# Will this change to a Trainium2 kernel pass its check?

The kernel runs 3 model parts in a row (qformer, siglip, santa) on the 8 cores of one Trainium2 chip. It is written with Tile and Bass and kept as a source tree under src/, which a build step joins into one file. The check builds it, runs it in the instruction-level simulator with the race detector on, and compares the outputs with a reference. The source before the change passes.

## The change

~~~diff
--- a/src/qformer/layer.py
+++ b/src/qformer/layer.py
@@ -18,29 +18,26 @@
         s.hand(p.mix_give, (s.pe, s.pe.n))
     p.o.send(k, 0)
 def first_out(k, p):
-    with Section(k, "q_keys") as s:
-        turned = memory.turn(k, s, p, range(6))
-        inputs.turn_own(k, s, p, 3, k.stack2.turn(k, s, 4))
-        memory.keys(k, s, p, 0, 10, turned)
-        s.pe.wait(*turned.values())
     with Section(k, "q_out0") as s:
+        turned = memory.turn(k, s, p, range(5))
+        own = inputs.turn_own(k, s, p, 3, k.stack2.turn(k, s, 4))
+        s.pe.wait(*turned.values(), own)
         ps, a = p.o.fold(k, s, 0)
         marks = []
-        fill = [lambda s: memory.keys(k, s, p, 10, 13), lambda s: memory.keys(k, s, p, 13, 16)]
-        fill += [lambda s: marks.append(memory.keys(k, s, p, 16, 22)), lambda s: memory.keys_out(k, s, p, 1, marks[0])]
-        residual.close(k, s, p, ps, (a,), ("q_g_a", "q_b_a", None), fill)
-        memory.keys_out(k, s, p, 0, marks[0])
+        keys = lambda lo, hi: lambda s: marks.append(memory.keys(k, s, p, lo, hi, turned))
+        fill = [lambda s: turned.update(memory.turn(k, s, p, range(5, 6))), keys(0, 4), keys(4, 22)]
+        residual.close(k, s, p, ps, (a,), ("q_g_a", "q_b_a", None), [*fill, lambda s: memory.keys_out(k, s, p, 1, marks[-1])])
+        memory.keys_out(k, s, p, 0, marks[-1])
     p.x[0].send(k, lambda: k.x.within_pair("k", p.kT, p.k_give))
 def cross_queries(k, p):
     with Section(k, "q_cross_q") as s:
         memory.values(k, s, p, (0,))
         s.dve.wait(k.stack3.turn(k, s, 0))
         cross_attention.query_bias(k, s, p)
+        cross_attention.queries(k, s, p)
         memory.values(k, s, p, (1,))
         for give in p.v_give:
             s.hand(give, (s.act, s.act.n), (s.dve, s.dve.n))
-        cross_attention.queries(k, s, p)
-        warm(k, 2)
     k.x.within_pair("v", p.v, p.v_give)
 def cross_half(k, p):
     with Section(k, "q_cross") as s:
@@ -58,7 +55,7 @@
         ps, a = project(k, s, lambda c: p.w_co[:, c, :], lambda c: p.mix_got[:, c, :], 8, 6, 0)
         residual.close(k, s, p, ps, (a,), ("q_g_c", "q_b_c", "q_b_down"), [lambda s: warm(k, 1), lambda s: warm(k, 2)])
         p.b_up.make(k, s, lambda j, m: p.w_up[:, j, 128 * m : 128 * m + 128], 6, "q_b_c", [(0, 3, 128, "q_b_up", 0)], 4)
-        warm(k, 16)
+        warm(k, 15)
         k.nc.scalar.preload_act_table_set("gelu_apprx_tanh_and_others")
     p.x[1].send(k)
 def ffn(k, p):
@@ -70,7 +67,7 @@
     with Section(k, "q_down") as s:
         down(k, s, p.w_down, p.hid, [], p.y, 1, FF_BLOCKS, (6,))
         k.nc.scalar.preload_act_table_set("natural_log_exp_and_others")
-        warm(k, 19)
+        warm(k, 18)
     p.y.send(k, 1)
 def close(k, s, p):
     s.dve.touch(k.norm.near, p.r, p.y0T)
--- a/src/qformer/memory.py
+++ b/src/qformer/memory.py
@@ -9,16 +9,14 @@
     for g in groups:
         lo, hi = 2 * g, min(2 * g + 2, 11)
         nat, first = (p.mem_nat[0], 0) if hi <= 6 else (p.mem_nat[1], 6)
-        if g - len(TURN) in freed:
-            s.pe.wait(freed[g - len(TURN)])
+        if g == 4 and 0 in freed:
+            s.pe.wait(freed[0])
         views = [nat[:, t, 128 * (j - first) : 128 * (j - first) + 128] for j in range(lo, hi) for t in range(4)]
-        ps, ins = turn_blocks(k, views, TURN[g % len(TURN)], 128)
+        ps, ins = turn_blocks(k, views, TURN[g], 128)
         a = s.pe.did(ins)
-        line, copy = (s.act, k.nc.scalar.copy) if g in (1, 3) else (s.dve, k.nc.vector.tensor_copy)
+        line, copy = (s.act, k.nc.scalar.copy) if g % 2 else (s.dve, k.nc.vector.tensor_copy)
         line.wait(a)
         freed[g] = line.did(copy(p.memT[:, lo:hi, :].rearrange("p j (t r) -> p (j t) r", r=128), ps))
-        if g + len(TURN) not in groups:
-            s.hand(TURN[g % len(TURN)], freed[g])
     return freed
 def keys(k, s, p, lo, hi, turned={}):
     for i in range(lo, hi):
--- a/src/qformer/plan.py
+++ b/src/qformer/plan.py
@@ -2,9 +2,9 @@
 from src.common.attend import Rings
 from src.common.carry import Carried
 from src.common.halves import Gathered, Scattered
-SELF = Rings(rows=(0, 1), shifted=(2, 3), sums=(5,), outputs=(4,))
+SELF = Rings(rows=(0, 1), shifted=(2, 3), sums=(5,), outputs=(4, 6))
 CROSS = Rings(rows=(0, 1), shifted=(2, 3), sums=(5,), outputs=(4, 6))
-TURN = (7, 0, 1, 2)
+TURN = (7, 0, 1, 2, 7, 3)
 KEYS, VALUES = (6, 5), (4, 1)
 CUTS = (0, 6)
 class Plan:
--- a/src/santa/layer.py
+++ b/src/santa/layer.py
@@ -19,7 +19,7 @@
             s.pool.settle()
             s.pool.did(k.nc.gpsimd.memset(view, 0.0))
         projections.query_weights(k, s, p, 3)
-        warm(k, 5)
+        warm(k, 4)
 def new_weights(k, p):
     with Section(k, "t_new_weights") as s:
         projections.new_weights(k, s, p, 5)
--- a/src/siglip/residual.py
+++ b/src/siglip/residual.py
@@ -11,7 +11,7 @@
     fill = [lambda s: None, lambda s: warm(k, 3)]
     layer_norm(k, s, y0T[:], [ready], 6, 3, 32, EPS, None, 3, IN_CUTS, emit, fill)
     p.b_pack.make(k, s, lambda j, i: p.w_qkv[:, j, i, :], 9, "s_b_a", [(0, 4, 108, "s_pack", 0)], 5)
-    warm(k, 7)
+    warm(k, 4)
     for lo, hi in ((0, 6), (6, 9)):
         s.dve.did(nc.vector.tensor_tensor(p.xb[:, lo:hi, :], y0T[:, 0 : hi - lo, :], wide("s_b_o", 32, lo, hi), ALU.add))
 def middle(k, s, p, ps, ready):
@@ -25,5 +25,5 @@
     s.dve.did(nc.vector.tensor_tensor(p.xb[:], p.r[:], wide("s_b_down", 32), ALU.add))
     w = lambda j, m: p.w_up[:, j, 128 * m : min(128 * m + 128, FF + REST)]
     p.b_up.make(k, s, w, 9, "s_b_m", [(0, 4, 128, "s_b_up", 0), (4, 1, REST, "s_b_up_rest", 0)], 4)
-    warm(k, 10)
+    warm(k, 9)
 
~~~

## Review

The diff rewrites turn in src/qformer/memory.py, drops its hand of the TURN banks, and adds bank 3. This look reads that file: which banks, waits and hands do turn, keys, keys_out and values use?

~~~text
$ cat -n src/qformer/memory.py | sed -n '1,75p'
1	from concourse import mybir
2	from src.common.matmul import chain
3	from src.common.turn import turn_blocks
4	from src.qformer.plan import KEYS, TURN, VALUES
5	ALU = mybir.AluOpType
6	ACT = mybir.ActivationFunctionType
7	def turn(k, s, p, groups):
8	    freed = {}
9	    for g in groups:
10	        lo, hi = 2 * g, min(2 * g + 2, 11)
11	        nat, first = (p.mem_nat[0], 0) if hi <= 6 else (p.mem_nat[1], 6)
12	        if g - len(TURN) in freed:
13	            s.pe.wait(freed[g - len(TURN)])
14	        views = [nat[:, t, 128 * (j - first) : 128 * (j - first) + 128] for j in range(lo, hi) for t in range(4)]
15	        ps, ins = turn_blocks(k, views, TURN[g % len(TURN)], 128)
16	        a = s.pe.did(ins)
17	        line, copy = (s.act, k.nc.scalar.copy) if g in (1, 3) else (s.dve, k.nc.vector.tensor_copy)
18	        line.wait(a)
19	        freed[g] = line.did(copy(p.memT[:, lo:hi, :].rearrange("p j (t r) -> p (j t) r", r=128), ps))
20	        if g + len(TURN) not in groups:
21	            s.hand(TURN[g % len(TURN)], freed[g])
22	    return freed
23	def keys(k, s, p, lo, hi, turned={}):
24	    for i in range(lo, hi):
25	        j, h = divmod(i, 2)
26	        if i % 4 == 0 and i // 4 in turned:
27	            s.pe.wait(turned[i // 4])
28	        ins = k.nc.tensor.matmul(k.arena.bank(KEYS[h]), lhsT=p.w_ck[:, j, 64 * h : 64 * h + 128], rhs=p.memT[:, j, :], start=j == 0, stop=j == 10)
29	    return s.pe.did(ins)
30	def keys_out(k, s, p, h, ready):
31	    ps, bias, give = k.arena.bank(KEYS[h]), k.col(f"q_b_ck{h}"), p.k_give[h]
32	    line = (s.act, s.dve)[h]
33	    line.wait(ready)
34	    if h:
35	        a = line.did(k.nc.vector.tensor_scalar(give[:], ps, bias, None, ALU.add))
36	    else:
37	        a = line.did(k.nc.scalar.activation(give[:], ps, ACT.Identity, bias=bias))
38	    s.hand(KEYS[h], a)
39	    s.hand(give, a)
40	def values(k, s, p, banks):
41	    nc = k.nc
42	    for b in banks:
43	        bank = VALUES[b]
44	        ps = k.arena.bank(bank)[:, 0:384].rearrange("p (t c) -> p t c", c=192)
45	        for t in range(2):
46	            at = 128 * (2 * b + t)
47	            ins = chain(nc, ps[:, t, :], [(p.memT[:, j, at : at + 128], p.w_cv[:, j, :]) for j in range(11)])
48	        a = s.pe.did(ins)
49	        line, copy = (s.dve, nc.vector.tensor_copy) if b else (s.act, nc.scalar.copy)
50	        line.wait(a)
51	        for h in range(2):
52	            out = p.v_give[h][:, 256 * b : 256 * b + 256].rearrange("p (t c) -> p t c", c=128)
53	            a = line.did(copy(out, ps[:, :, 64 * h : 64 * h + 128]))
54	        s.hand(bank, a)
~~~

The file shows turn filling TURN banks, handing each after its last copy, and keys accumulating in KEYS banks with a wait through turned every fourth index. The diff rewrites first_out in src/qformer/layer.py. What stands before q_out0, and which later sections follow it?

~~~text
$ cat -n src/qformer/layer.py | sed -n '1,62p'
1	from concourse import mybir
2	from src.common.ffn import down, up
3	from src.common.lines import Section
4	from src.common.out_proj import project
5	from src.common.warm import warm
6	from src.qformer import cross_attention, inputs, memory, residual, self_attention
7	from src.qformer.config import FF_BLOCKS
8	ALU = mybir.AluOpType
9	def self_half(k, p):
10	    with Section(k, "q_in") as s:
11	        warm(k, 6)
12	        inputs.turn_x(k, s, p)
13	    with Section(k, "q_self") as s:
14	        work = self_attention.project(k, s, p)
15	        a = self_attention.run(k, s, p, work)
16	        warm(k, 3)
17	        down(k, s, p.w_o, p.mix_give[:].rearrange("p s t -> p (s t)").unsqueeze(1), [a], p.o, 0, (128,), (1, 3, 6))
18	        s.hand(p.mix_give, (s.pe, s.pe.n))
19	    p.o.send(k, 0)
20	def first_out(k, p):
21	    with Section(k, "q_keys") as s:
22	        turned = memory.turn(k, s, p, range(6))
23	        inputs.turn_own(k, s, p, 3, k.stack2.turn(k, s, 4))
24	        memory.keys(k, s, p, 0, 10, turned)
25	        s.pe.wait(*turned.values())
26	    with Section(k, "q_out0") as s:
27	        ps, a = p.o.fold(k, s, 0)
28	        marks = []
29	        fill = [lambda s: memory.keys(k, s, p, 10, 13), lambda s: memory.keys(k, s, p, 13, 16)]
30	        fill += [lambda s: marks.append(memory.keys(k, s, p, 16, 22)), lambda s: memory.keys_out(k, s, p, 1, marks[0])]
31	        residual.close(k, s, p, ps, (a,), ("q_g_a", "q_b_a", None), fill)
32	        memory.keys_out(k, s, p, 0, marks[0])
33	    p.x[0].send(k, lambda: k.x.within_pair("k", p.kT, p.k_give))
34	def cross_queries(k, p):
35	    with Section(k, "q_cross_q") as s:
36	        memory.values(k, s, p, (0,))
37	        s.dve.wait(k.stack3.turn(k, s, 0))
38	        cross_attention.query_bias(k, s, p)
39	        memory.values(k, s, p, (1,))
40	        for give in p.v_give:
41	            s.hand(give, (s.act, s.act.n), (s.dve, s.dve.n))
42	        cross_attention.queries(k, s, p)
43	        warm(k, 2)
44	    k.x.within_pair("v", p.v, p.v_give)
45	def cross_half(k, p):
46	    with Section(k, "q_cross") as s:
47	        s.act.touch(k.attn.pT, k.attn.recip)
48	        s.dve.touch(k.attn.diag, k.attn.maxes, p.mix_give)
49	        cross_attention.run(k, s, p)
50	        warm(k, 7)
51	    k.x.scatter("mix1", p.mix_got[:], p.mix_give[:])
52	def second_out(k, p):
53	    with Section(k, "q_out1") as s:
54	        s.dve.wait(p.b_co.make(k, s, lambda c, j: p.w_co[:, c, 128 * j : 128 * j + 128], 8, "q_b_cv", [(0, 6, 128, "q_b_co", 0)], 3))
55	        s.dve.did(k.nc.vector.tensor_tensor(p.xb[:], p.xb[:], p.b_co.wide(6, 32), ALU.add))
56	        s.dve.settle()
57	        k.stack4.turn(k, s, 5)
58	        ps, a = project(k, s, lambda c: p.w_co[:, c, :], lambda c: p.mix_got[:, c, :], 8, 6, 0)
59	        residual.close(k, s, p, ps, (a,), ("q_g_c", "q_b_c", "q_b_down"), [lambda s: warm(k, 1), lambda s: warm(k, 2)])
60	        p.b_up.make(k, s, lambda j, m: p.w_up[:, j, 128 * m : 128 * m + 128], 6, "q_b_c", [(0, 3, 128, "q_b_up", 0)], 4)
61	        warm(k, 16)
62	        k.nc.scalar.preload_act_table_set("gelu_apprx_tanh_and_others")
~~~

This file calls turn and keys; src/qformer/memory.py, printed above, shows turn copying groups into memT and handing TURN banks, and keys reading memT. The diff to this file moves the call of inputs.turn_own from q_keys to q_out0. Where are turn_own, turn_blocks, layer_norm, fold, hand and Section defined across src/?

~~~text
$ grep -rnE 'def (turn_own|turn_blocks|layer_norm|fold|hand|warm|close|turn|did|wait|settle|bank|touch)\(|class (Section|Line|Arena|Rings)' src
src/common/turn.py:2:def turn_blocks(k, views, bank, rows):
src/common/norm.py:16:def layer_norm(k, s, x, ready, own, twice, width, eps, gain, bank, cuts, emit, fill=()):
src/common/halves.py:30:    def fold(self, k, s, bank):
src/common/warm.py:5:def warm(k, n, cols=512):
src/common/arena.py:6:class Arena:
src/common/arena.py:28:    def bank(self, i, dtype=F32):
src/common/lines.py:2:class Line:
src/common/lines.py:5:    def did(self, ins):
src/common/lines.py:9:    def wait(self, *marks):
src/common/lines.py:12:    def touch(self, *places):
src/common/lines.py:17:    def settle(self):
src/common/lines.py:20:class Section:
src/common/lines.py:27:    def hand(self, tensor, *marks):
src/common/vectors.py:22:    def turn(self, k, s, bank):
src/common/exchange.py:54:    def close(self):
src/common/attend.py:7:class Rings:
src/qformer/layer.py:75:def close(k, s, p):
src/qformer/inputs.py:17:def turn_own(k, s, p, bank, vectors):
src/qformer/memory.py:7:def turn(k, s, p, groups):
src/qformer/residual.py:6:def close(k, s, p, ps, ready, names, fill=(), end=False):
src/santa/keys.py:5:def turn(k, s, p, banks, groups=range(4)):
src/siglip/layer.py:39:def close(k, s, p, group, bank):
~~~

The section q_keys precedes q_out0, which folds through bank 0 and passes fills to residual.close; q_cross_q and later sections follow. The grep put layer_norm at src/common/norm.py line 16. In which order does it run the fills, and which bank does it write?

~~~text
$ cat -n src/common/norm.py | sed -n '1,75p'
1	from concourse import mybir
2	from src.common.arena import BF, F32
3	from src.common.matmul import chain
4	ALU = mybir.AluOpType
5	ACT = mybir.ActivationFunctionType
6	class Norm:
7	    def __init__(self, put):
8	        self.cen, self.out, self.sq = put("n_cen", [128, 288], F32), put("n_out", [128, 288], F32), put("n_sq", [128, 288], BF)
9	        self.near, self.rstd = put("n_near", [128, 288], BF), put("n_rstd", [128, 32], F32)
10	def total(k, ps, xb, r):
11	    def make(view):
12	        out = r if view is None else view
13	        ins = k.nc.vector.tensor_tensor(out, ps, xb, ALU.add)
14	        return (out, ins) if view is None else ins
15	    return make
16	def layer_norm(k, s, x, ready, own, twice, width, eps, gain, bank, cuts, emit, fill=()):
17	    nc, norm = k.nc, k.norm
18	    counted = lambda j: (k.consts.twos if j < twice else k.consts.ones)[:]
19	    pe, act, dve, pool = s.pe, s.act, s.dve, s.pool
20	    n = own + twice
21	    view = lambda t, m: t[:, 0 : m * width].rearrange("p (j t) -> p j t", t=width)
22	    over = lambda ap, m: ap.unsqueeze(1).broadcast_to([128, m, width])
23	    cen, sq, out, rstd = view(norm.cen, own), view(norm.sq, own), view(norm.out, n), norm.rstd[:, 0:width]
24	    mean, var = (k.arena.bank(b)[:, 0:width] for b in (bank, bank + 1))
25	    fill, near = list(fill), x
26	    if isinstance(x, tuple):
27	        near, x = x
28	    elif callable(x):
29	        near, total = view(norm.near, own), x
30	        dve.wait(*ready)
31	        ready = [dve.did(total(near))]
32	        x, a = total(None)
33	        dve.wait(dve.did(a))
34	    if fill:
35	        fill.pop(0)(s)
36	    pe.wait(*ready)
37	    a = pe.did(chain(nc, mean, [(counted(j), near[:, j, :]) for j in range(own)]))
38	    dve.wait(a)
39	    centered = dve.did(nc.vector.scalar_tensor_tensor(cen, over(mean, own), -1.0 / (128 * n), x, ALU.mult, ALU.add))
40	    g = centered
41	    if gain:
42	        pool.wait(centered)
43	        g = pool.did(nc.gpsimd.tensor_tensor(out[:, 0:own, :], cen, gain(0, own), ALU.mult))
44	    if gain and twice:
45	        pool.settle()
46	        g = pool.did(nc.gpsimd.tensor_tensor(out[:, own:n, :], cen[:, 0:twice, :], gain(own, n), ALU.mult))
47	    dve.settle()
48	    a = dve.did(nc.vector.tensor_tensor(sq, cen, cen, ALU.mult))
49	    if fill:
50	        fill.pop(0)(s)
51	    pe.wait(a)
52	    a = pe.did(chain(nc, var, [(counted(j), sq[:, j, :]) for j in range(own)]))
53	    act.wait(a)
54	    a = act.did(nc.scalar.activation(rstd, var, ACT.Ln, scale=1.0 / (128 * n), bias=k.consts.eps(eps)))
55	    s.hand(bank, centered)
56	    s.hand(bank + 1, a)
57	    act.wait(a)
58	    a = act.did(nc.scalar.activation(rstd, rstd, ACT.Exp, scale=-0.5))
59	    if fill:
60	        fill.pop(0)(s)
61	    dve.wait(a, g)
62	    for lo, hi in zip(cuts, cuts[1:]):
63	        emit(lo, hi, (out if gain else cen)[:, lo:hi, :], over(rstd, hi - lo))
64	    if fill:
65	        fill.pop(0)(s)
~~~

The grep put turn_own at src/qformer/inputs.py line 17; the diff moves it, with bank 3, into q_out0 ahead of a later turn of group 5 through bank 3. Which engine drains its bank, and does the function hand the bank or order a later write?

~~~text
$ cat -n src/qformer/inputs.py | sed -n '1,45p'
1	from concourse import mybir
2	from src.common.turn import turn_blocks
3	from src.common.warm import warm
4	ALU = mybir.AluOpType
5	def turn_x(k, s, p):
6	    nc = k.nc
7	    xT, marks = p.xT[:].rearrange("p j (c i) -> p j c i", i=32), []
8	    for g, (rows, tokens, slots) in enumerate(((96, slice(0, 12), slice(0, 8)), (80, slice(12, 32), slice(0, 4)), (80, slice(12, 32), slice(4, 8)))):
9	        ps, ins = turn_blocks(k, [p.x_nat[g][:, 128 * j : 128 * j + 128] for j in range(6)], g, rows)
10	        a = s.pe.did(ins)
11	        line, copy = (s.act, nc.scalar.copy) if g == 1 else (s.dve, nc.vector.tensor_copy)
12	        line.wait(a)
13	        marks.append(line.did(copy(xT[:, :, slots, tokens], ps.rearrange("p j (c i) -> p j c i", c=slots.stop - slots.start))))
14	        if g:
15	            warm(k, 4, 128)
16	    s.hand(p.xT, *marks)
17	def turn_own(k, s, p, bank, vectors):
18	    ps, ins = turn_blocks(k, [p.x_own[:, 128 * j : 128 * j + 128] for j in range(6)], bank, 32)
19	    a = s.pe.did(ins)
20	    s.dve.wait(a, vectors)
21	    return s.dve.did(k.nc.vector.tensor_tensor(p.xb[:], ps, k.wide("q_b_o", 32), ALU.add))
~~~

The grep put Line and Section in src/common/lines.py; the diff drops turn's hand and group 5's wait on freed[1], and moves the wait on turned ahead of fold, with own added. What do did, wait, hand and the end of a Section order?

~~~text
$ cat -n src/common/lines.py | sed -n '1,75p'
1	import re
2	class Line:
3	    def __init__(self, engine, sem):
4	        self.engine, self.sem, self.n = engine, sem, 0
5	    def did(self, ins):
6	        ins.then_inc(self.sem, 1)
7	        self.n += 1
8	        return self, self.n
9	    def wait(self, *marks):
10	        for line, n in marks:
11	            self.engine.wait_ge(line.sem, n)
12	    def touch(self, *places):
13	        for place in places:
14	            first = [slice(0, 1)] * (len(place.shape) - 1) + [slice(0, 2)]
15	            self.did(self.engine.memzero(place[tuple(first)]))
16	        self.settle()
17	    def settle(self):
18	        if self.n:
19	            self.engine.wait_ge(self.sem, self.n)
20	class Section:
21	    def __init__(self, k, name):
22	        self.k, self.name, self.done, self.handed = k, name, {}, set()
23	        nc = k.nc
24	        engines = {"pe": nc.tensor, "act": nc.scalar, "dve": nc.vector, "pool": nc.gpsimd}
25	        self.pe, self.act, self.dve, self.pool = (Line(e, k.sems[n]) for n, e in engines.items())
26	        self.lines = self.pe, self.act, self.dve, self.pool
27	    def hand(self, tensor, *marks):
28	        tensor = self.k.arena.psum[tensor] if isinstance(tensor, int) else tensor
29	        for line, n in marks:
30	            self.done.setdefault((line.sem, n), []).append(tensor[:])
31	        self.handed.add(tensor.name)
32	    def counted(self, sem, total, *tensors):
33	        self.done[(sem, total)] = [t[:] for t in tensors]
34	        self.handed.update(t.name for t in tensors)
35	    def __enter__(self):
36	        self.guard = self.k.tc.tile_critical(name=self.name, done=self.done)
37	        self.guard.__enter__()
38	        return self
39	    def __exit__(self, kind, value, trace):
40	        if kind is None:
41	            tensors = self.k.arena.tensors
42	            for line in self.lines:
43	                if not line.n:
44	                    continue
45	                body = " ".join(str(i) for i in self.k.nc.cur_bb.bb.instructions if str(i.engine) == str(line.engine.engine))
46	                named = dict.fromkeys(re.findall(r"sym_ap\(([^)]*)\)", body))
47	                rest = [tensors[n][:] for n in named if n in tensors and n not in self.handed]
48	                self.done.setdefault((line.sem, line.n), []).extend(rest)
49	        return self.guard.__exit__(kind, value, trace)
~~~

The grep put Arena.bank at line 28 of src/common/arena.py; both turn and keys take banks through it or turn_blocks. Are the banks tracked tiles with handed releases, or raw memory that the section must order itself?

~~~text
$ cat -n src/common/arena.py | sed -n '1,60p'
1	from concourse import mybir
2	BF = mybir.dt.bfloat16
3	F32 = mybir.dt.float32
4	SIZE = {BF: 2, F32: 4}
5	SLAB = 206 * 1024
6	class Arena:
7	    def __init__(self, nc):
8	        self.nc = nc
9	        self.base = (nc.sbuf_base + 31) // 32 * 32
10	        self.slab = nc.alloc_sbuf_tensor("slab", [128, SLAB], mybir.dt.uint8)
11	        self.top = 0
12	        self.psum = [nc.alloc_psum_tensor(f"bank{i}", [128, 512], F32) for i in range(8)]
13	        self.tensors = {t.name: t for t in self.psum}
14	    def at(self, name, shape, dtype, offset):
15	        n = SIZE[dtype]
16	        for s in shape[1:]:
17	            n *= s
18	        end = offset + (n + 31) // 32 * 32
19	        assert end <= SLAB, f"{name} ends at {end}, past the slab"
20	        t = self.nc.alloc_sbuf_tensor_at(name, list(shape), dtype, offset=self.base + offset)
21	        self.tensors[t.name] = t
22	        return t, end
23	    def region(self, name, size):
24	        r = Region(self, name, self.top, size)
25	        self.top += size
26	        assert self.top <= SLAB, f"{name} ends at {self.top}"
27	        return r
28	    def bank(self, i, dtype=F32):
29	        ap = self.psum[i][:]
30	        return ap if dtype == F32 else ap.bitcast(dtype)
31	class Region:
32	    def __init__(self, arena, name, start, size):
33	        self.arena, self.name, self.start, self.size, self.top = arena, name, start, size, start
34	    def put(self, name, shape, dtype):
35	        t, self.top = self.arena.at(name, shape, dtype, self.top)
36	        assert self.top <= self.start + self.size, f"{name} ends at {self.top - self.start} of {self.size} in {self.name}"
37	        return t
38	    def again(self, offset=0):
39	        return Region(self.arena, self.name, self.start + offset, self.size - offset)
~~~

The banks are eight raw PSUM tensors; inside a Section the printed code orders their use by waits on marks. Open hazards: bank 3 after group 5, bank 6 in SELF outputs against down, q_cross_q reordered, SBUF freed late. Which bank does residual.close pass to layer_norm?

~~~text
$ cat -n src/qformer/residual.py | sed -n '1,40p'
1	from concourse import mybir
2	from src.common.norm import layer_norm, total
3	from src.qformer.config import EPS
4	from src.qformer.plan import CUTS
5	ALU = mybir.AluOpType
6	def close(k, s, p, ps, ready, names, fill=(), end=False):
7	    nc, dve, wide = k.nc, s.dve, k.wide
8	    gain, bias, following = names
9	    x = p.x[0]
10	    def emit(lo, hi, scaled, rstd):
11	        to = p.y0T if end else x.give[x.part(lo)]
12	        if end:
13	            dve.did(nc.vector.tensor_tensor(scaled, scaled, rstd, ALU.mult))
14	            dve.settle()
15	            dve.did(nc.vector.tensor_tensor(to[:], scaled, wide(bias, 32), ALU.add))
16	        else:
17	            s.hand(to, dve.did(nc.vector.tensor_tensor(to[:], scaled, rstd, ALU.mult)))
18	    cuts = (0, 6) if end else CUTS
19	    layer_norm(k, s, total(k, ps, p.xb[:], p.r[:]), ready, 6, 0, 32, EPS, lambda lo, hi: wide(gain, 32, lo, hi), 1, cuts, emit, fill)
20	    if end:
21	        return dve, dve.n
22	    view = lambda t: t[:, 0:192].rearrange("p (j t) -> p j t", t=32)
23	    rstd = k.norm.rstd[:].unsqueeze(1).broadcast_to([128, 6, 32])
24	    dve.did(nc.vector.tensor_tensor(p.xb[:], view(k.norm.out), rstd, ALU.mult))
25	    for name in (bias, following) if following else (bias,):
26	        dve.settle()
27	        dve.did(nc.vector.tensor_tensor(p.xb[:], p.xb[:], wide(name, 32), ALU.add))
~~~

residual.close passes bank 1, so layer_norm writes banks 1 and 2, not 3; bank 3 after group 5 is not overwritten there. The diff edits src/qformer/plan.py. In which regions does it put mem_nat, x_own, memT, k_give, r and xb, now all used in one section?

~~~text
$ cat -n src/qformer/plan.py | sed -n '1,75p'
1	from src.common.arena import BF, F32
2	from src.common.attend import Rings
3	from src.common.carry import Carried
4	from src.common.halves import Gathered, Scattered
5	SELF = Rings(rows=(0, 1), shifted=(2, 3), sums=(5,), outputs=(4,))
6	CROSS = Rings(rows=(0, 1), shifted=(2, 3), sums=(5,), outputs=(4, 6))
7	TURN = (7, 0, 1, 2)
8	KEYS, VALUES = (6, 5), (4, 1)
9	CUTS = (0, 6)
10	class Plan:
11	    def __init__(self, m):
12	        p = m.early.put
13	        self.w_q, self.w_k, self.w_v, self.w_cq = (p(n, [128, 6, 128], BF) for n in ("w_q", "w_k", "w_v", "w_cq"))
14	        self.x_nat = [p("x_nat0", [96, 768], BF), p("x_nat1", [80, 768], BF), p("x_nat2", [80, 768], BF)]
15	        self.x_own = p("x_own", [32, 768], BF)
16	        self.mem_nat = [p("mem_nat0", [128, 4, 768], BF), p("mem_nat1", [128, 4, 640], BF)]
17	        self.w_ck, self.w_cv = (p(n, [128, 11, 192], BF) for n in ("w_ck", "w_cv"))
18	        self.memT = p("memT", [128, 11, 512], BF)
19	        p = m.outs.put
20	        self.w_o, self.w_co = p("w_o", [128, 1, 768], BF), p("w_co", [128, 8, 768], BF)
21	        p = m.kept.put
22	        self.y0T = p("y0T", [128, 6, 32], BF)
23	        self.y0 = p("y0", [32, 768], BF)
24	        p = m.work.put
25	        self.w_up = p("w_up", [128, 6, 384], BF)
26	        self.w_down = p("w_down", [128, 3, 768], BF)
27	        self.xT = p("xT", [128, 6, 256], BF)
28	        self.row_v = p("q_row_v", [1, 128], BF)
29	        self.masked_bias = p("masked_bias", [128, 2], F32)
30	        self.b_cq, self.b_up, self.b_co = Carried(p, "c_b_cq", 1), Carried(p, "c_b_up", 3), Carried(p, "c_b_co", 6)
31	        self.qz = p("qz", [128, 3, 128], BF)
32	        self.kT = p("kT", [128, 2, 512], BF)
33	        self.v = p("v", [128, 2, 4 * 128], BF)
34	        self.kT_self = p("kT_self", [128, 256], BF)
35	        self.v_self = p("v_self", [128, 2, 128], BF)
36	        self.k_give, self.v_give = ([p(f"{n}_give{h}", [128, 512], BF) for h in range(2)] for n in "kv")
37	        self.mix_give = p("mix_give", [128, 8, 32], BF)
38	        self.mix_got = p("mix_got", [128, 8, 32], BF)
39	        self.o = Scattered(p, "o", CUTS)
40	        self.xb = p("xb", [128, 6, 32], F32)
41	        self.r = p("r", [128, 6, 32], F32)
42	        x0 = Gathered(p, "x0", CUTS, 32)
43	        self.x = [x0, Gathered(p, "x1", CUTS, 32, x0.give)]
44	        self.hid = p("hid", [128, 3, 256], BF)
45	        self.y = Scattered(p, "y", (0, 4, 6))
46	    def shared(self):
47	        return [self.kT, self.v, self.mix_got, *self.o.got, *self.x[0].all, *self.x[1].all, *self.y.got]
~~~

plan.py puts those tensors by name in region order, in m.early and m.work; which region lies under which stays unread. SELF outputs gain bank 6, and down in q_self takes banks (1, 3, 6). The grep put Rings in src/common/attend.py line 7: how are outputs drained and waited for?

~~~text
$ cat -n src/common/attend.py | sed -n '1,80p'
1	from concourse import mybir
2	from src.common.arena import BF, F32
3	from src.common.matmul import chain
4	from src.common.warm import BANK
5	ALU = mybir.AluOpType
6	ACT = mybir.ActivationFunctionType
7	class Rings:
8	    def __init__(self, rows, shifted, sums, outputs):
9	        self.rows, self.shifted, self.sums, self.outputs = rows, shifted, sums, outputs
10	    def banks(self):
11	        return [*self.rows, *self.shifted, *self.sums, *self.outputs]
12	def attend(k, s, units, tiles, values, scale, rings, scratch, finish, fill=()):
13	    nc, ones, ident = k.nc, k.consts.ones, k.consts.ident
14	    pe, act, dve = s.pe, s.act, s.dve
15	    diag, pT, maxes, recip = scratch
16	    pieces = -(-tiles // 4)
17	    each = tiles // pieces
18	    groups, value_marks = values
19	    fill, read, turned, exped, freed, summed = list(fill), [], [], [], [], []
20	    def maxima(u):
21	        q, keys, ready = units[u]
22	        m = q.shape[-1]
23	        pe.wait(*ready)
24	        for c in range(pieces):
25	            i = u * pieces + c
26	            if i >= len(rings.rows):
27	                pe.wait(read[i - len(rings.rows)])
28	            ps = k.arena.bank(rings.rows[i % len(rings.rows)])[0:m, 0 : 128 * each]
29	            a = pe.did(nc.tensor.matmul(ps, lhsT=q, rhs=keys[:, 128 * each * c : 128 * each * (c + 1)], start=True, stop=True))
30	            dve.wait(a)
31	            read.append(dve.did(nc.vector.tensor_reduce(maxes[0:m, 2 * u + c : 2 * u + c + 1], ps, mybir.AxisListType.X, ALU.max)))
32	        top, a = maxes[0:m, 2 * u : 2 * u + 1], read[-1]
33	        if pieces == 2:
34	            dve.wait(a)
35	            a = dve.did(nc.vector.tensor_tensor(top, top, maxes[0:m, 2 * u + 1 : 2 * u + 2], ALU.max))
36	        dve.wait(a)
37	        turned.append(dve.did(nc.vector.tensor_scalar(diag[0:m, u, 0:m], ident[0:m, 0:m], top, -1.0, ALU.mult, ALU.mult)))
38	    def weights(u):
39	        q, keys, _ = units[u]
40	        m = q.shape[-1]
41	        pe.wait(turned[u])
42	        for c in range(pieces):
43	            i = u * pieces + c
44	            if i >= len(rings.shifted):
45	                pe.wait(exped[i - len(rings.shifted)])
46	            ps = k.arena.bank(rings.shifted[i % len(rings.shifted)])[:, 0 : m * each]
47	            shift = diag[0:m, u, 0:m].unsqueeze(1).broadcast_to([m, each, m])
48	            nc.tensor.matmul(ps, lhsT=ones[0:m, :], rhs=shift, start=True, stop=False)
49	            for t in range(each):
50	                at = 128 * (each * c + t)
51	                ins = nc.tensor.matmul(ps[:, m * t : m * t + m], lhsT=keys[:, at : at + 128], rhs=q, start=False, stop=t == each - 1)
52	            a = pe.did(ins)
53	            act.wait(a)
54	            exped.append(act.did(nc.scalar.activation(pT[:, u, each * c : each * (c + 1), 0:m], ps.rearrange("p (t q) -> p t q", q=m), ACT.Exp, scale=scale)))
55	    def weigh(u):
56	        m = units[u][0].shape[-1]
57	        if u >= len(rings.sums):
58	            pe.wait(summed[u - len(rings.sums)])
59	        if u >= len(rings.outputs):
60	            pe.wait(freed[u - len(rings.outputs)])
61	        total = k.arena.bank(rings.sums[u % len(rings.sums)])[:, 0:m]
62	        for c in range(pieces):
63	            pe.wait(exped[u * pieces + c])
64	            pairs = [(ones[:], pT[:, u, t, 0:m]) for t in range(each * c, each * (c + 1))]
65	            ins = chain(nc, total, pairs, start=c == 0, stop=c == pieces - 1)
66	        a = pe.did(ins)
67	        r = recip[:, 128 * (u % 4) : 128 * (u % 4) + m]
68	        act.wait(a)
69	        a = act.did(nc.scalar.activation(r, total, ACT.Ln))
70	        summed.append(a)
71	        act.wait(a)
72	        inverse = act.did(nc.scalar.activation(r, r, ACT.Exp, scale=-1.0))
73	        pe.wait(*value_marks)
74	        o = k.arena.bank(rings.outputs[u % len(rings.outputs)])
75	        for rows, cols, value in groups(u):
76	            ins = chain(nc, o[rows, cols], [(value(t), pT[:, u, t, 0:m]) for t in range(tiles)])
77	        a = pe.did(ins)
78	        freed.append(finish(u, o, r, (inverse, a)))
79	    n, lead = len(units), 1 if len(rings.rows) == 2 else 2
80	    for step in range(n + lead + 1):
~~~

attend.py gives output bank u modulo the ring, waits freed only from u equal to its length, and drains through finish. Bank 6 thus has no freed wait at unit 1. Its path comes from layer.py's self_attention: does project or run use bank 6 earlier, and which mark does down await?

~~~text
$ cat -n src/qformer/self_attention.py | sed -n '1,75p'
1	from concourse import mybir
2	from src.common.attend import attend
3	from src.common.matmul import chain
4	from src.common.warm import warm
5	from src.qformer import heads
6	from src.qformer.config import SCALE
7	from src.qformer.plan import SELF
8	ACT = mybir.ActivationFunctionType
9	def project(k, s, p):
10	    nc, a, pe, act, ones = k.nc, k.arena, s.pe, s.act, k.consts.ones
11	    kps, qps = a.bank(3)[:, 0:256], a.bank(4)[:, 0:256]
12	    vps = a.bank(6)[:, 0:256].rearrange("p (t c) -> p t c", c=128)
13	    m = pe.did(chain(nc, kps, [(p.w_k[:, j, :], p.xT[:, j, :]) for j in range(6)]))
14	    warm(k, 5, 128)
15	    n = pe.did(chain(nc, qps, [(p.w_q[:, j, :], p.xT[:, j, :]) for j in range(6)]))
16	    turned = k.stack.turn(k, s, 7)
17	    for line in (act, s.dve, s.pool):
18	        line.wait(turned)
19	    act.wait(m)
20	    keys = act.did(nc.scalar.activation(p.kT_self[:], kps, ACT.Identity, bias=k.col("q_b_k")))
21	    act.wait(heads.mask_bias(k, s, p, k.col("q_b_q"), 0))
22	    m = n
23	    units = heads.queries(k, s, p, qps, m, lambda lo, hi: k.col("q_b_q", parts=hi - lo, start=lo), 0)
24	    made = []
25	    def values(t):
26	        chain(nc, vps[:, t, :], [(p.xT[:, j, 128 * t : 128 * t + 128], p.w_v[:, j, :]) for j in range(6)], stop=False)
27	        m = pe.did(nc.tensor.matmul(vps[:, t, :], lhsT=ones[0:1, :], rhs=p.row_v[:], start=False, stop=True))
28	        if t:
29	            act.wait(m)
30	            made.append(act.did(nc.scalar.copy(p.v_self[:], vps)))
31	            s.hand(6, made[0])
32	    return keys, units, values, made
33	def run(k, s, p, work):
34	    keys, units, values, made = work
35	    values(0)
36	    units = [(p.qz[:, u, :], p.kT_self[:], [keys, *units[u]]) for u in range(3)]
37	    groups = heads.whole(lambda t: p.v_self[:, t, :])
38	    fill = [lambda s: None, lambda s: values(1)]
39	    return attend(k, s, units, 2, (groups, made), SCALE, SELF, k.attn.views(3, 2), heads.finish(k, s, p), fill)[-1]
~~~

project copies bank 6 out on act as made[0], which attend awaits before each output. Left: whether unit 1's drain of bank 6 precedes down, whether fold's mark covers turn_own's xb write, and which bank queries takes beside values(1). Which engines and banks do heads.finish, fold and queries name?

~~~text
$ grep -rnE 'def (fold|finish|queries|query_bias|down)\(|return ps, |return .*pe\.did|self\.got\[|def [a-z]+\(u, |mix_give\[|heads\.(queries|finish)|bank\([0-9]|s\.hand\([0-9]|p\.qz|, o\[|, o,|BANK =|dve\.wait\(\*' src
src/common/turn.py:8:    return ps, ins
src/common/turn.py:15:    return ps, ins
src/common/norm.py:30:        dve.wait(*ready)
src/common/halves.py:29:        k.x.scatter(self.names()[i], self.got[i][:], self.give[i][:])
src/common/halves.py:30:    def fold(self, k, s, bank):
src/common/halves.py:36:        return ps.rearrange("p (j t) -> p j t", t=w), s.pe.did(ins)
src/common/warm.py:1:BANK = 7
src/common/ffn.py:20:def down(k, s, w, hid, ready, y, i, blocks, banks, turns=range(3)):
src/common/out_proj.py:6:    return ps, s.pe.did(ins)
src/common/attend.py:76:            ins = chain(nc, o[rows, cols], [(value(t), pT[:, u, t, 0:m]) for t in range(tiles)])
src/common/attend.py:78:        freed.append(finish(u, o, r, (inverse, a)))
src/qformer/self_attention.py:11:    kps, qps = a.bank(3)[:, 0:256], a.bank(4)[:, 0:256]
src/qformer/self_attention.py:12:    vps = a.bank(6)[:, 0:256].rearrange("p (t c) -> p t c", c=128)
src/qformer/self_attention.py:23:    units = heads.queries(k, s, p, qps, m, lambda lo, hi: k.col("q_b_q", parts=hi - lo, start=lo), 0)
src/qformer/self_attention.py:31:            s.hand(6, made[0])
src/qformer/self_attention.py:36:    units = [(p.qz[:, u, :], p.kT_self[:], [keys, *units[u]]) for u in range(3)]
src/qformer/self_attention.py:39:    return attend(k, s, units, 2, (groups, made), SCALE, SELF, k.attn.views(3, 2), heads.finish(k, s, p), fill)[-1]
src/qformer/layer.py:17:        down(k, s, p.w_o, p.mix_give[:].rearrange("p s t -> p (s t)").unsqueeze(1), [a], p.o, 0, (128,), (1, 3, 6))
src/qformer/layer.py:51:    k.x.scatter("mix1", p.mix_got[:], p.mix_give[:])
src/qformer/memory.py:29:    return s.pe.did(ins)
src/qformer/heads.py:4:def queries(k, s, p, ps, ready, bias, which):
src/qformer/heads.py:8:    a = dve.did(nc.vector.tensor_scalar(p.qz[low, 0, :], ps[low, 0:128], bias(0, 64), None, ALU.add))
src/qformer/heads.py:10:    b = act.did(nc.scalar.activation(p.qz[up, 1, :], ps[up, 128:256], ACT.Identity, bias=bias(64, 128)))
src/qformer/heads.py:11:    c = dve.did(nc.vector.tensor_scalar(p.qz[low, 2, :], ps[low, 128:256], bias(0, 64), m[low, :], ALU.add, ALU.mult))
src/qformer/heads.py:13:    d = act.did(nc.scalar.activation(p.qz[up, 2, :], ps[up, 0:128], ACT.Identity, bias=masked, scale=m[up, :]))
src/qformer/heads.py:18:        s.pool.did(k.nc.gpsimd.memset(p.qz[rows, u, :], 0.0))
src/qformer/heads.py:24:def finish(k, s, p):
src/qformer/heads.py:26:    g = p.mix_give[:].rearrange("p s t -> p (s t)")
src/qformer/heads.py:27:    def run(u, o, r, marks):
src/qformer/heads.py:28:        dve.wait(*marks)
src/qformer/heads.py:31:            return dve.did(nc.vector.tensor_tensor(g[rows, 128 * u : 128 * u + 128], o[rows, 0:128], r[rows, :], ALU.mult))
src/qformer/heads.py:33:            a = dve.did(nc.vector.scalar_tensor_tensor(g[rows, cols], o[rows, 0:128], m[rows, :], r[rows, :], ALU.mult, ALU.mult))
src/qformer/cross_attention.py:6:def query_bias(k, s, p):
src/qformer/cross_attention.py:11:def queries(k, s, p):
src/qformer/cross_attention.py:12:    ps = k.arena.bank(3)[:, 0:256]
src/qformer/cross_attention.py:14:    heads.queries(k, s, p, ps, a, lambda lo, hi: p.b_cq.col(0, lo, hi), 1)
src/qformer/cross_attention.py:17:    units = [(p.qz[:, u, :], kT, []) for u in range(3)]
src/qformer/cross_attention.py:18:    a = attend(k, s, units, 8, (heads.whole(lambda t: v[:, 128 * t : 128 * t + 128]), []), SCALE, CROSS, k.attn.views(3, 8), heads.finish(k, s, p))
src/santa/layer.py:42:    k.x.gather("t_mix", p.mix_all[:, 0:8, :], p.mix_give[:])
src/santa/layer.py:48:        ps = k.arena.bank(0)[:, 0:256]
(51 lines in all)
~~~

The result shows heads.finish draining outputs through dve, fold returning a PE mark, warm on bank 7, and cross queries on bank 3, apart from VALUES banks 4 and 1. Bodies of fold, down, query_bias and stack.turn stay unread. Does the check agree that the changed order keeps each bank and tile guarded?

## Verdict

1. The change folds q_keys into q_out0, moves group 5 and the keys into the norm's fills, gives SELF bank 6, and moves queries before values(1).
2. xb: a section boundary stood between turn_own's DVE write and the norm's read. Now PE waits for own before fold; fold returns a PE mark (halves.py:36), and norm.py:30 makes DVE wait for it. Closed.
3. Banks 7, 0, 1, 2: group 4 waits for freed[0]; PE waits for groups 0 to 4 before fold takes bank 0 and layer_norm banks 1 and 2 (residual.py:19). Closed.
4. Bank 3: group 5 follows the wait for own, which covers turn_own's read. Its ACT copy precedes the Ln on ACT, and keys waits for turned[5] at index 20 (memory.py:26). Closed.
5. marks[-1] is read after keys(4, 22), since norm.py pops fills in order. Closed.
6. Bank 6 in q_self: made[0] is awaited before outputs (attend.py:73). Finish writes through dve (heads.py:28-33), so the last mark, awaited by down, likely covers unit 1. The body of down is unread.
7. queries uses bank 3, values(1) bank 1; moving values removes no guard visible in it. query_bias is unread.
8. Still open: region overlap in SBUF and the unread bodies of fold, down and stack.turn. The weightiest risk, xb, comes out ordered.

Forecast: passes.

## The check

~~~text
tile_stack_qformer_siglip_santa.py: 44 modules, 1639 lines
Relative error of output 0 in the simulator: 3.554e-03
Relative error of output 1 in the simulator: 4.890e-03
Relative error of output 2 in the simulator: 5.670e-03
1 passed
~~~

## What the pass rests on

The check passed, though a pass does not show why. The wait on own before fold looks weightiest. This look reads src/common/halves.py around fold: does fold itself make PE or DVE wait on anything that would also cover own?

~~~text
$ cat -n src/common/halves.py | sed -n '1,60p'
1	from src.common.arena import BF
2	def spans(cuts):
3	    return list(zip(cuts, cuts[1:]))
4	class Gathered:
5	    def __init__(self, put, name, cuts, width, give=None):
6	        self.name, self.cuts, self.width = name, cuts, width
7	        self.give = give or [put(f"{name}_give{i}", [128, hi - lo, width], BF) for i, (lo, hi) in enumerate(spans(cuts))]
8	        self.all = [put(f"{name}_all{i}", [128, 8, (hi - lo) * width], BF) for i, (lo, hi) in enumerate(spans(cuts))]
9	    def names(self):
10	        return [f"{self.name}_{i}" for i in range(len(self.all))]
11	    def part(self, j):
12	        return int(j >= self.cuts[1])
13	    def block(self, j):
14	        i = self.part(j)
15	        return self.all[i][:].rearrange("p c (j t) -> p c j t", t=self.width)[:, :, j - self.cuts[i], :]
16	    def own(self, j):
17	        i = self.part(j)
18	        return self.give[i][:, j - self.cuts[i], :]
19	    def send(self, k, between=None):
20	        for n, got, given in zip(self.names(), self.all, self.give):
21	            k.x.gather(n, got[:], given[:].rearrange("p j t -> p (j t)"), between if got is self.all[-1] else None)
22	class Scattered:
23	    def __init__(self, put, name, cuts, width=32):
24	        self.name, self.cuts, self.width = name, cuts, width
25	        self.give, self.got = ([put(f"{name}_{n}{i}", [128, 8, width * (hi - lo)], BF) for i, (lo, hi) in enumerate(spans(cuts))] for n in ("give", "got"))
26	    def names(self):
27	        return [f"{self.name}_{i}" for i in range(len(self.got))]
28	    def send(self, k, i):
29	        k.x.scatter(self.names()[i], self.got[i][:], self.give[i][:])
30	    def fold(self, k, s, bank):
31	        w = self.width
32	        ps = k.arena.bank(bank)[:, 0 : w * self.cuts[-1]]
33	        for (lo, hi), got in zip(spans(self.cuts), self.got):
34	            for c in range(8):
35	                ins = k.nc.tensor.matmul(ps[:, w * lo : w * hi], lhsT=k.consts.ident[:], rhs=got[:, c, :], start=c == 0, stop=c == 7)
36	        return ps.rearrange("p (j t) -> p j t", t=w), s.pe.did(ins)
~~~

The check passed with the wait on own in place. If that wait is removed, turn_own's DVE write of xb and the norm's DVE read lie on one engine. Does the race detector in lib/concourse treat two instructions of one engine as ordered without a semaphore wait?

~~~text
$ grep -rnE 'RaceCondition|same.engine|race.detect|[Pp]ipelin.*(engine|race)' lib/concourse
(library or docs, not printed)
~~~

The first_out hunk is in src/ after the pass. This look reads the changed src/qformer/layer.py: how does the wait line read?

~~~text
$ cat -n src/qformer/layer.py | sed -n '18,45p'
18	        s.hand(p.mix_give, (s.pe, s.pe.n))
19	    p.o.send(k, 0)
20	def first_out(k, p):
21	    with Section(k, "q_out0") as s:
22	        turned = memory.turn(k, s, p, range(5))
23	        own = inputs.turn_own(k, s, p, 3, k.stack2.turn(k, s, 4))
24	        s.pe.wait(*turned.values(), own)
25	        ps, a = p.o.fold(k, s, 0)
26	        marks = []
27	        keys = lambda lo, hi: lambda s: marks.append(memory.keys(k, s, p, lo, hi, turned))
28	        fill = [lambda s: turned.update(memory.turn(k, s, p, range(5, 6))), keys(0, 4), keys(4, 22)]
29	        residual.close(k, s, p, ps, (a,), ("q_g_a", "q_b_a", None), [*fill, lambda s: memory.keys_out(k, s, p, 1, marks[-1])])
30	        memory.keys_out(k, s, p, 0, marks[-1])
31	    p.x[0].send(k, lambda: k.x.within_pair("k", p.kT, p.k_give))
32	def cross_queries(k, p):
33	    with Section(k, "q_cross_q") as s:
34	        memory.values(k, s, p, (0,))
35	        s.dve.wait(k.stack3.turn(k, s, 0))
36	        cross_attention.query_bias(k, s, p)
37	        cross_attention.queries(k, s, p)
38	        memory.values(k, s, p, (1,))
39	        for give in p.v_give:
40	            s.hand(give, (s.act, s.act.n), (s.dve, s.dve.n))
41	    k.x.within_pair("v", p.v, p.v_give)
42	def cross_half(k, p):
43	    with Section(k, "q_cross") as s:
44	        s.act.touch(k.attn.pT, k.attn.recip)
45	        s.dve.touch(k.attn.diag, k.attn.maxes, p.mix_give)
~~~

halves.py lines 30-36 show fold issuing PE matmuls and returning a PE mark. The grep did not show whether one engine counts as ordered. Does taking own out of the wait on line 24 make the check fail?

The wait on own at layer.py line 24 replaces the old section boundary. It makes fold's PE mark, awaited by DVE at norm.py line 30, follow turn_own's write of p.xb, and keeps PE's group 5 transposes off bank 3 until DVE has read turn_own's result there. Without it, nothing in the lines read orders the DVE read of p.xb after that write, or the PE overwrite of bank 3 after that read, so the race detector should report a data race.

~~~diff
--- a/src/qformer/layer.py
+++ b/src/qformer/layer.py
@@ -21,7 +21,7 @@
     with Section(k, "q_out0") as s:
         turned = memory.turn(k, s, p, range(5))
         own = inputs.turn_own(k, s, p, 3, k.stack2.turn(k, s, 4))
-        s.pe.wait(*turned.values(), own)
+        s.pe.wait(*turned.values())
         ps, a = p.o.fold(k, s, 0)
         marks = []
         keys = lambda lo, hi: lambda s: marks.append(memory.keys(k, s, p, lo, hi, turned))
~~~

The build should succeed and the run should stop with a RaceCondition, either on xb between turn_own's DVE write and the norm's DVE read, or on bank 3 between that DVE read of PSUM and PE's group 5 transposes.

~~~text
tile_stack_qformer_siglip_santa.py: 44 modules, 1639 lines
E   concourse.bass_interp.WorkerRaceCondition: Worker process crashed during simulation: 1 (exit code 1), 2 (exit code 1), 3 (exit code 1), 5 (exit code 1), 6 (exit code 1), 7 (exit code 1), 8 (exit code 1)
E   Worker 1 raised bass_rust.PsumBankConflict: PSUM bank conflict (core 0): PE WRITE(bank3) and the earlier DVE READ(bank3) both use PSUM bank 3, partitions 0-31, and nothing orders them: the earlier instruction is DVE instruction #26 and engine PE is only synchronized with DVE instructions through #23. Two engines may not access one 2048-byte PSUM bank within the same 32-partition quadrant at the same time, reads included and whether or not their bytes overlap (here partitions 0-127 on DVE and 0-127 on PE): the bank is one single-ported RAM per partition and the hardware does not arbitrate. On trn2 the NEFF runs to completion and NRT reports TRAINIUM_NC_ERROR_TYPE_PSUM_COLLISION (NRT_EXEC_COMPLETED_WITH_ERR, code 1004), a colliding read can return corrupted data and a colliding Activation or DVE write is mostly dropped; measured for every pairing of a PE write, an Activation read or write and a DVE read or write in one block, clean across quadrants and across banks. Order the two with a semaphore wait, or put them on different banks. (neuron-cc's scheduler fences such pairs, in a p
E   Prior Instruction I-656 : DVE TensorTensor wait:S[line_dve]>=25 out=[dt.float32@timed_kernel/xb_158_set:[[192, 128], [1, 192]]] in=[dt.bfloat16@bank3_set:[[1024, 128], [1, 192]], dt.float32@timed_kernel/stack1_cols_111_set:[[20, 128], [1, 6], [0, 32]]] op=AluOpType.add  update:S[line_dve]++1 layer=timed_kernel
E   Current Instruction I-674 :  PE Matmult out=[dt.bfloat16@bank3_set:[[1024, 128], [1, 128]]] in=[dt.bfloat16@timed_kernel/ident_96_set:[[128, 128], [1, 128]], dt.bfloat16@timed_kernel/mem_nat1_129_set+512:[[2560, 128], [1, 128]]] start_tensor_calc=True stop_tensor_calc=True is_transpose=True tile_size=(128, 128) tile_position=(0, 0)  layer=timed_kernel
E   Prior READ AP: PhysicalAccessPattern(ap=[[1024, 128], [1, 192]], offset=0, dtype=dt.bfloat16, dynamic_ap_info=None, memref='bank3', memsetref='bank3_set', shape_register=None, bass_ap=None)
E   Current WRITE AP: PhysicalAccessPattern(ap=[[1024, 128], [1, 128]], offset=0, dtype=dt.bfloat16, dynamic_ap_info=None, memref='bank3', memsetref='bank3_set', shape_register=None, bass_ap=None)
E   Prior Instruction Traceback:
E     File "test_sim_stack_qformer_siglip_santa.py", line 1161, in test_tile_stack_qformer_siglip_santa
E       _rtest()
E     File "test_sim_stack_qformer_siglip_santa.py", line 867, in test_tile_stack_qformer_siglip_santa
E       _ret = tile_stack_qformer_siglip_santa_kernel(tc, ins, outs)
E     File "src/main.py:14, in tile_stack_qformer_siglip_santa_kernel
E       schedule__run(tc, ins, outs)
E     File "src/schedule.py:77, in schedule__run
E       qformer_layer__first_out(k, p)
E     File "src/qformer/layer.py:23, in qformer_layer__first_out
E       own = qformer_inputs__turn_own(k, s, p, 3, k.stack2.turn(k, s, 4))
E     File "src/qformer/inputs.py:21, in qformer_inputs__turn_own
E       return s.dve.did(k.nc.vector.tensor_tensor(p.xb[:], ps, k.wide("q_b_o", 32), qformer_inputs__ALU.add))
E   Current Instruction Traceback:
E     File "test_sim_stack_qformer_siglip_santa.py", line 1161, in test_tile_stack_qformer_siglip_santa
E       _rtest()
E     File "test_sim_stack_qformer_siglip_santa.py", line 867, in test_tile_stack_qformer_siglip_santa
E       _ret = tile_stack_qformer_siglip_santa_kernel(tc, ins, outs)
E     File "src/main.py:14, in tile_stack_qformer_siglip_santa_kernel
E       schedule__run(tc, ins, outs)
E     File "src/schedule.py:77, in schedule__run
E       qformer_layer__first_out(k, p)
E     File "src/qformer/layer.py:29, in qformer_layer__first_out
E       qformer_residual__close(k, s, p, ps, (a,), ("q_g_a", "q_b_a", None), [*fill, lambda s: qformer_memory__keys_out(k, s, p, 1, marks[-1])])
E     File "src/qformer/residual.py:19, in qformer_residual__close
E       common_norm__layer_norm(k, s, common_norm__total(k, ps, p.xb[:], p.r[:]), ready, 6, 0, 32, qformer_config__EPS, lambda lo, hi: wide(gain, 32, lo, hi), 1, cuts, emit, fill)
E     File "src/common/norm.py:35, in common_norm__layer_norm
E       fill.pop(0)(s)
E     File "src/qformer/layer.py:28, in <lambda>
E       fill = [lambda s: turned.update(qformer_memory__turn(k, s, p, range(5, 6))), keys(0, 4), keys(4, 22)]
E     File "src/qformer/memory.py:15, in qformer_memory__turn
E       ps, ins = common_turn__turn_blocks(k, views, qformer_plan__TURN[g], 128)
E     File "src/common/turn.py:7, in common_turn__turn_blocks
E       ins = k.nc.tensor.transpose(ps[:, j, :], v, k.consts.ident[0:rows, 0:rows])
E   (The other workers' errors are in this exception's `raised`, and on stderr.)
1 failed
~~~

## Why

In src/qformer/layer.py, PE waits at line 24 for own, the mark of turn_own's DVE instruction, which reads bank 3 and writes xb. The group 5 transposes into bank 3 come later on PE, in the first fill of layer_norm. With own taken out of that wait, the run stopped with PsumBankConflict on bank 3: PE was synchronized with DVE only through #23, and the earlier read was #26. By the code, the same wait also puts fold's PE mark, which DVE awaits at norm.py line 30, after the write of xb; the runs do not isolate this second role, nor the other reordered accesses.

In these runs, the group 5 refill of bank 3 in q_out0 held with a PE wait on the mark of turn_own's earlier DVE read, and failed with that mark taken out.

Read before the verdict: src/qformer/memory.py:1-75, src/qformer/layer.py:1-62, src/common/norm.py:1-75, src/qformer/inputs.py:1-45, src/common/lines.py:1-75, src/common/arena.py:1-60, src/qformer/residual.py:1-40, src/qformer/plan.py:1-75, src/common/attend.py:1-80, src/qformer/self_attention.py:1-75.
